# Will this change to a Trainium2 kernel pass its check?

The kernel runs 3 model parts in a row (vith, minicpm2, bitnet) on the 8 cores of one Trainium2 chip. It is written with Tile and Bass and kept as a source tree under src/, which a build step joins into one file. The check builds it, runs it in the instruction-level simulator with the race detector on, and compares the outputs with a reference. The source before the change passes.

## The change

~~~diff
--- a/src/bitnet/cache.py
+++ b/src/bitnet/cache.py
@@ -1,6 +1,6 @@
 from src.bitnet.config import E, PAIRS
 from src.common import transpose
-from src.common.group import BULK
+from src.common.group import MIDDLE
 from src.common.kit import ALU
 from src.common.weave_cost import pe
 def turn(k):
@@ -9,7 +9,7 @@
     k.kept["b.kT"] = kT
     for n, first in enumerate(range(0, PAIRS, 8)):
         count = min(8, PAIRS - first)
-        ps = transpose.blocks(k, BULK, [kn[:, p // 2, E * (p % 2) : E * (p % 2) + E] for p in range(first, first + count)])
+        ps = transpose.blocks(k, MIDDLE, [kn[:, p // 2, E * (p % 2) : E * (p % 2) + E] for p in range(first, first + count)])
         to = kT[:, 128 * first : 128 * (first + count)].rearrange("e (m p r) -> e m r p", p=128, r=2)
         transpose.copy(k, "act" if n % 2 else "dve", to, ps[:].rearrange("e (m r) p -> e m r p", r=2))
         yield pe(count, 128)
--- a/src/common/down.py
+++ b/src/common/down.py
@@ -15,8 +15,8 @@
             yield pe(c.tiles, 2 * c.e)
         x = k.traffic.piece([got[n]])
         x.scatter(got[n][:], part[:], "R (S u) (o f) -> S (o u) R f", o=8)
-        x.arrive(g.n == 1)
-    yield Wait(LANDED if g.n == 1 else BIG)
+        x.arrive(g.leads)
+    yield Wait(LANDED if g.leads else BIG)
 def sum_shares(k, c, g, x1):
     nc, got = k.nc, k.kept[f"{c.tag}.got{g.tag}"]
     y = k.kept[f"{c.tag}.y{g.tag}"] = k.sbuf(f"{c.tag}.y{g.tag}", [128, g.n, c.e])
@@ -26,7 +26,7 @@
             nc.tensor.matmul(ps[:], k.ident[:], got[t][:, r, :], start=r == 0, stop=r == 7)
         nc.vector.scalar_tensor_tensor(out=y[:, t, :], in0=ps[:], scalar=c.branch, in1=x1[:, t, :], op0=ALU.mult, op1=ALU.add)
         yield pe(8, c.e)
-def deliver(k, c, g, out):
+def deliver(k, c, g, n):
     whole = k.traffic.whole[c.tag]
     y, lo = k.kept[f"{c.tag}.y{g.tag}"], 128 * g.first
     rows = whole[lo : lo + g.tokens, :]
@@ -35,7 +35,7 @@
         owner.gather_rows(x, rows[128 * t : 128 * t + 128, :], y[:, t, :])
     x.arrive()
     for l in range(2):
-        to, from_ = owner.eighths(out[lo : lo + g.tokens, :], False), owner.eighths(rows, True)
+        to, from_ = owner.eighths(k.outs[n][lo : lo + g.tokens, :], False), owner.eighths(rows, True)
         k.nc.sync.dma_start(out=to[:, :, l, :], in_=from_[:, :, l, :])
     yield 0.0
 
--- a/src/common/exchange.py
+++ b/src/common/exchange.py
@@ -1,10 +1,10 @@
 from contextlib import contextmanager
 from src.common.weave_cost import LANDED
 CHIP = [list(range(8))]
-PIECES = 34
+PIECES = 38
 OWN_TIME = 1.7
 HELD_BACK = 9
-SLOTS = {"f": (7680, 6144), "b": (9216, 9216)}
+SLOTS = {"f": (7680, 6144), "m": (6144, 6144), "l": (3072, 3072)}
 HELD = {"x": 3072}
 WHOLE = {"v": (512, 1280), "m": (512, 1536)}
 _BYTES = {**{f"{c}{n}": size for c, sizes in SLOTS.items() for n, size in enumerate(sizes)}, **HELD}
--- a/src/common/group.py
+++ b/src/common/group.py
@@ -12,6 +12,9 @@
     def n(self):
         return len(self.tiles)
     @property
+    def leads(self):
+        return self.tag == "f"
+    @property
     def first(self):
         return self.tiles[0]
     @property
@@ -19,5 +22,7 @@
         return 128 * len(self.tiles)
 ALL = Group("a", (0, 1, 2, 3), (0, 1, 2, 3, 4, 5, 6, 7))
 FAST = Group("f", (0,), (0, 1, 2))
-BULK = Group("b", (1, 2, 3), (3, 4, 5, 6, 7))
+MIDDLE = Group("m", (1, 2), (3, 4, 5))
+LAST = Group("l", (3,), (6, 7))
+GROUPS = (FAST, MIDDLE, LAST)
 
--- a/src/common/owner.py
+++ b/src/common/owner.py
@@ -10,7 +10,7 @@
     k.kept[f"{c.tag}.mixg{g.tag}"] = mixg
     x = k.traffic.piece([mixg])
     x.scatter(mixg[:], mix[:], "R (S u) i f -> S (R u) i f")
-    x.arrive(g.n == 1)
+    x.arrive(g.leads)
 def turned_mix(k, c, g):
     mz, mixg = k.kept[f"{c.tag}.mz{g.tag}"], k.kept[f"{c.tag}.mixg{g.tag}"]
     for t in range(g.n):
@@ -39,7 +39,7 @@
     out = k.kept[key][:, 8 * t : 8 * t + 8, :]
     x = k.traffic.piece([out])
     x.gather(out, hT[:].rearrange("p f u -> p (f u)"), "R p c -> S p R c")
-    x.arrive(g.n == 1)
+    x.arrive(g.leads)
 def tokens(g, gathered, f):
     return gathered[:, :, 16 * f : 16 * f + 16]
 def gather_rows(x, out, rows):
--- a/src/minicpm2/mlp.py
+++ b/src/minicpm2/mlp.py
@@ -6,7 +6,7 @@
 def run(k, g):
     yield from k.stream.need("m.wg", "m.wu", "m.wdown")
     nc, h, ws = k.nc, k.kept[f"m.h2g{g.tag}"], (k.kept["m.wg"], k.kept["m.wu"])
-    yield Wait(LANDED if g.n == 1 else BIG)
+    yield Wait(LANDED if g.leads else BIG)
     hid = k.sbuf(f"m.hid{g.tag}", [128, MT, g.tokens])
     for m in range(MT):
         both = []
--- a/src/minicpm2/plan.py
+++ b/src/minicpm2/plan.py
@@ -1,7 +1,7 @@
-from src.common.group import BULK, FAST
+from src.common.group import GROUPS
 from src.minicpm2.config import COLS, D, KT, MINE, MT, WIDTH
 E = D // 8
-BOTH = lambda s: (f"{s}.f", f"{s}.b")
+ALL = lambda s: tuple(f"{s}.{g.tag}" for g in GROUPS)
 def _group(g):
     t, n = g.tag, g.n
     enter, qkv, att, mid, mlp = ((f"m.{s}.{t}",) for s in ("in", "qkv", "att", "mid", "mlp"))
@@ -11,7 +11,7 @@
         *[(f"m.{s}{j}{t}", n * b, qkv) for s, b in (("raw", 256), ("ra", 512), ("rb", 512)) for j in range(2)], (f"m.vT{t}", n * 256, qkv),
         (f"m.negmax{t}", n * MINE * 2, att), (f"m.rs{t}", MINE * 4, att), *[(f"m.p{j}{t}", 4 * MINE * 256, att) for j in range(2)],
         (f"m.mix{t}", n * COLS * 2, mlp), (f"m.mixg{t}", n * E * 2, mid), (f"m.mz{t}", n * KT * 96, mid),
-        (f"m.x1{t}", n * E * 4, ("b.norm",) if t == "f" else ("m.out.b",)),
+        (f"m.x1{t}", n * E * 4, ("b.norm",) if t == "f" else (f"m.out.{t}",)),
         (f"m.n2s{t}", 2 * n * 4, mid), (f"m.n2j{t}", E * 4, mid), (f"m.n2h{t}", n * E * 2, mid),
         *[(f"m.h2T{t}{i}", KT * 32, (f"out.m{t}",)) for i in range(n)],
         *[(f"m.silu{j}{t}", n * 512, mlp) for j in range(2)], (f"m.hid{t}", MT * n * 256, mlp),
@@ -19,11 +19,11 @@
         (f"m.y{t}", n * E * 2, ("end",)),
     ]
 REGIONS = [
-    *[(f"m.w{n}", KT * c * 2, BOTH("m.qkv")) for n, c in (("q", COLS), ("k", WIDTH), ("v", WIDTH))],
-    *[(f"m.{n}{s}", 4 * w * 2, ("turns",)) for n in ("cos", "sin") for s, w in (("", 32), ("4", 128))], ("m.turn", 2048, BOTH("m.qkv")),
-    ("m.q", 4 * MINE * 256, BOTH("m.att")), ("m.k", 1024, BOTH("m.att")), ("m.v", 4 * (WIDTH + 1) * 2, BOTH("m.att")),
-    ("m.wo", KT * D * 2, BOTH("m.mid")),
-    ("m.wg", KT * 960, BOTH("m.mlp")), ("m.wu", KT * 960, BOTH("m.mlp")), ("m.wdown", MT * D * 2, BOTH("m.mlp")),
-    *_group(FAST), *_group(BULK),
+    *[(f"m.w{n}", KT * c * 2, ALL("m.qkv")) for n, c in (("q", COLS), ("k", WIDTH), ("v", WIDTH))],
+    *[(f"m.{n}{s}", 4 * w * 2, ("turns",)) for n in ("cos", "sin") for s, w in (("", 32), ("4", 128))], ("m.turn", 2048, ALL("m.qkv")),
+    ("m.q", 4 * MINE * 256, ALL("m.att")), ("m.k", 1024, ALL("m.att")), ("m.v", 4 * (WIDTH + 1) * 2, ALL("m.att")),
+    ("m.wo", KT * D * 2, ALL("m.mid")),
+    ("m.wg", KT * 960, ALL("m.mlp")), ("m.wu", KT * 960, ALL("m.mlp")), ("m.wdown", MT * D * 2, ALL("m.mlp")),
+    *[r for g in GROUPS for r in _group(g)],
 ]
 
--- a/src/minicpm2/qkv.py
+++ b/src/minicpm2/qkv.py
@@ -27,7 +27,7 @@
 def run(k, g):
     nc, h = k.nc, k.kept[f"m.h1g{g.tag}"]
     yield from k.stream.need("m.wq", "m.wk", "m.wv", "m.turn")
-    yield Wait(LANDED if g.n == 1 else BIG)
+    yield Wait(LANDED if g.leads else BIG)
     wq, wk, wv = (k.kept[f"m.w{n}"] for n in "qkv")
     for t, parts in ((1, ((0, wq, 128), (64, wk, 0))), (0, ((0, wq, 0), (64, wq, 64)))):
         ps = k.bank(g, [128, g.tokens])
--- a/src/minicpm2/rotation.py
+++ b/src/minicpm2/rotation.py
@@ -1,5 +1,5 @@
 from src.common import transpose
-from src.common.group import BULK
+from src.common.group import MIDDLE
 from src.common.kit import ALU
 def load(k):
     for name in ("cos", "sin"):
@@ -14,6 +14,6 @@
         nc.gpsimd.tensor_scalar(out=raw["sin"][:, :, j, :], in0=raw["sin"][:, :, j, :], scalar1=-1.0, scalar2=None, op0=ALU.mult)
     turn = k.kept["m.turn"] = k.sbuf("m.turn", [128, 2, 512])
     for n, name in enumerate(("cos", "sin")):
-        ps = transpose.blocks(k, BULK, [raw[name][:, i, :, :].rearrange("p j e -> p (j e)") for i in range(4)])
+        ps = transpose.blocks(k, MIDDLE, [raw[name][:, i, :, :].rearrange("p j e -> p (j e)") for i in range(4)])
         transpose.copy(k, "act", turn[:, n, :], ps[:].rearrange("p i t -> p (i t)"))
 
--- a/src/schedule.py
+++ b/src/schedule.py
@@ -1,3 +1,4 @@
+from functools import partial
 from src.bitnet import attention as b_attention
 from src.bitnet import cache as b_cache
 from src.bitnet import config as b_config
@@ -8,7 +9,7 @@
 from src.bitnet import qkv as b_qkv
 from src.bitnet import weights as b_weights
 from src.common import consts, down, exchange, owner, widen
-from src.common.group import BULK, FAST
+from src.common.group import FAST, GROUPS, LAST, MIDDLE
 from src.common.weave import weave
 from src.minicpm2 import attention as m_attention
 from src.minicpm2 import config as m_config
@@ -33,7 +34,7 @@
 OWN_BYTES = 2 * sum(n // 8 for _, n in OWN_ROWS)
 ALWAYS = [("c.ident", 256), ("c.ident32", 512), ("c.ones", 256), ("c.cols", 512), ("c.eps", 32), ("c.masks", 512), ("c.swap", 256),
           ("c.unit", 512), ("c.own", OWN_BYTES), ("c.widen", 10 * 256), ("c.packed", 4 * sum(n // 128 for _, n in PACKED))]
-LONG = ["b.turn", "m.turn", "m.q", "m.k", "m.v", "v.mzf", "v.mzb", "v.xresf", "v.xresb", "v.qk", "v.v"]
+LONG = ["b.turn", "m.turn", "m.q", "m.k", "m.v", *[f"v.{n}{g.tag}" for g in GROUPS for n in ("mz", "xres")], "v.qk", "v.v"]
 FIRST = [("c.cols16", 256), ("c.eighths", OWN_BYTES), ("c.spread", 256), ("c.packed16", 2 * sum(n // 128 for _, n in PACKED))]
 REGIONS = [*[(n, b, ("end",)) for n, b in ALWAYS], *[(n, b, ("prepare",)) for n, b in FIRST], *v_plan.REGIONS, *m_plan.REGIONS, *b_plan.REGIONS, *exchange.REGIONS]
 def _start(k):
@@ -47,7 +48,7 @@
     columns = consts.load_columns(k, "c.cols", COLUMNS, k.nc.gpsimd)
     m_rotation.load(k)
     k.packed.update(consts.packed_columns(k, "c.packed", PACKED, k.nc.gpsimd))
-    for g in (FAST, BULK):
+    for g in GROUPS:
         owner.blank_mix(k, v_config.CFG, g)
     m_qkv.prepare(k)
     k.kept["widen"] = widen.prepare(k, "c.widen", v_config.D, m_config.D)
@@ -57,37 +58,35 @@
     k.kept["prepare"] = own, columns
 def _prepare(k):
     own, columns = k.kept["prepare"]
-    k.own = consts.own_rows(k, BULK, OWN_ROWS, own)
+    k.own = consts.own_rows(k, MIDDLE, OWN_ROWS, own)
     v_weights.residual(k)
-    k.cols = consts.columns(k, "c.cols", BULK, *columns)
+    k.cols = consts.columns(k, "c.cols", MIDDLE, *columns)
     yield 0.5
 def _prepare_rotations(k):
     b_cache.rotation(k)
     m_rotation.prepare(k)
     yield 1.0
-F, B = (FAST,), (BULK,)
 LOG = False
 LEAD = [
-    ("v.att.f", v_attention.run, F), ("v.mid.f", v_mid.run, F), ("v.mlp.f", v_mlp.run, F),
-    ("m.in.f", m_enter.run, F), ("m.qkv.f", m_qkv.run, F), ("m.att.f", m_attention.run, F), ("m.mid.f", m_mid.run, F), ("m.mlp.f", m_mlp.run, F),
+    ("v.att.f", v_attention.run, (FAST,)), ("v.mid.f", v_mid.run, (FAST,)), ("v.mlp.f", v_mlp.run, (FAST,)),
+    ("m.in.f", m_enter.run, (FAST,)), ("m.qkv.f", m_qkv.run, (FAST,)), ("m.att.f", m_attention.run, (FAST,)),
+    ("m.mid.f", m_mid.run, (FAST,)), ("m.mlp.f", m_mlp.run, (FAST,)),
     ("b.norm", b_norm.run, ()), ("b.qkv", b_qkv.run, ()), ("b.attn", b_attention.run, ()), ("b.oproj", b_oproj.run, ()),
     ("b.up", b_mlp.up, ()), ("b.down", b_mlp.down, ()),
 ]
-FILL = [
-    ("prepare", _prepare, ()), ("v.att.b", v_attention.run, B), ("turns", _prepare_rotations, ()), ("v.mid.b", v_mid.run, B),
-    ("v.mlp.b", v_mlp.run, B), ("m.in.b", m_enter.run, B),
-    ("b.keys", b_cache.turn, ()), ("m.qkv.b", m_qkv.run, B), ("m.att.b", m_attention.run, B),
-    ("out.vf", down.deliver, None), ("out.vb", down.deliver, None),
-    ("m.mid.b", m_mid.run, B), ("m.mlp.b", m_mlp.run, B), ("m.out.b", m_mlp.out, B),
-    ("out.mf", down.deliver, None), ("out.mb", down.deliver, None),
-]
+def _fill(g, before, between):
+    t, a = g.tag, (g,)
+    return [
+        *before, (f"v.att.{t}", v_attention.run, a), (f"v.mid.{t}", v_mid.run, a), (f"v.mlp.{t}", v_mlp.run, a), (f"m.in.{t}", m_enter.run, a),
+        *between, (f"m.qkv.{t}", m_qkv.run, a), (f"m.att.{t}", m_attention.run, a), (f"m.mid.{t}", m_mid.run, a), (f"m.mlp.{t}", m_mlp.run, a),
+        (f"m.out.{t}", m_mlp.out, a), (f"out.m{t}", down.deliver, (m_config.CFG, g, 1)),
+    ]
+MIDDLE_CHAIN = _fill(MIDDLE, [("prepare", _prepare, ())], [("b.keys", b_cache.turn, ()), ("out.vf", down.deliver, (v_config.CFG, FAST, 0))])
+LAST_CHAIN = _fill(LAST, [("turns", _prepare_rotations, ())], [("out.vm", down.deliver, (v_config.CFG, MIDDLE, 0)), ("out.vl", down.deliver, (v_config.CFG, LAST, 0))])
+LAST_CHAIN.append(("out.mf", down.deliver, (m_config.CFG, FAST, 1)))
 LOADS = [*v_weights.LOADS, *m_weights.LOADS, *b_weights.LOADS]
-OUT = {"out.vf": (v_config.CFG, FAST, 0), "out.vb": (v_config.CFG, BULK, 0), "out.mf": (m_config.CFG, FAST, 1), "out.mb": (m_config.CFG, BULK, 1)}
-def _made(k, stage, function, args):
-    if args is None:
-        c, g, n = OUT[stage]
-        return stage, lambda: function(k, c, g, k.outs[n])
-    return stage, lambda: function(k, *args)
+def _chain(k, stages):
+    return [(stage, partial(function, k, *args)) for stage, function, args in stages]
 def run(k):
     log = []
     def over(stage):
@@ -96,7 +95,7 @@
     with k.tc.manual_schedule(), exchange.traffic(k):
         _start(k)
         over("start")
-        weave([[_made(k, *s) for s in LEAD], [_made(k, *s) for s in FILL]], over, k.stream.pump, v_start.SPAN, log)
+        weave([_chain(k, c) for c in (LEAD, MIDDLE_CHAIN, LAST_CHAIN)], over, k.stream.pump, v_start.SPAN, log)
     if LOG:
         print(log)
 
--- a/src/vith/mlp.py
+++ b/src/vith/mlp.py
@@ -6,7 +6,7 @@
 def run(k, g):
     yield from k.stream.need("v.wup", "v.wdown")
     nc, h, w = k.nc, k.kept[f"v.h2g{g.tag}"], k.kept["v.wup"]
-    yield Wait(LANDED if g.n == 1 else BIG)
+    yield Wait(LANDED if g.leads else BIG)
     hid = k.sbuf(f"v.hid{g.tag}", [128, MT, g.tokens])
     for m in range(MT):
         ps = k.bank(g, [128, g.tokens])
--- a/src/vith/plan.py
+++ b/src/vith/plan.py
@@ -1,7 +1,7 @@
-from src.common.group import BULK, FAST
+from src.common.group import GROUPS
 from src.vith.config import COLS, D, KT, MINE, MT, WIDTH
 E = D // 8
-BOTH = lambda s: (f"{s}.f", f"{s}.b")
+ALL = lambda s: tuple(f"{s}.{g.tag}" for g in GROUPS)
 def _group(g):
     t, n = g.tag, g.n
     att, mid, mlp = ((f"{s}.{t}",) for s in ("v.att", "v.mid", "v.mlp"))
@@ -22,8 +22,8 @@
     *[(f"v.hT{i}", 2 * D, ("start",)) for i in range(4)],
     *[(f"v.w{n}", KT * COLS * 2, ("start",)) for n in "qkv"], ("v.bv", COLS * 2, ("start",)), ("v.xres", 4 * E * 2, ("prepare",)),
     *[(f"v.tok{i}", 2 * COLS * 2, ("start",)) for i in range(2)],
-    ("v.qk", 4 * 1024, BOTH("v.att")), ("v.v", 4 * MINE * (WIDTH + 1) * 2, BOTH("v.att")),
-    ("v.wo", KT * D * 2, BOTH("v.mid")), ("v.wup", KT * MT * 256, BOTH("v.mlp")), ("v.wdown", MT * D * 2, BOTH("v.mlp")),
-    *_group(FAST), *_group(BULK),
+    ("v.qk", 4 * 1024, ALL("v.att")), ("v.v", 4 * MINE * (WIDTH + 1) * 2, ALL("v.att")),
+    ("v.wo", KT * D * 2, ALL("v.mid")), ("v.wup", KT * MT * 256, ALL("v.mlp")), ("v.wdown", MT * D * 2, ALL("v.mlp")),
+    *[r for g in GROUPS for r in _group(g)],
 ]
 
--- a/src/vith/weights.py
+++ b/src/vith/weights.py
@@ -1,5 +1,5 @@
 import concourse.bass as bass
-from src.common.group import BULK, FAST, place
+from src.common.group import GROUPS, place
 from src.common.kit import ALU, F32
 from src.common.stream import Load
 from src.vith.config import CFG
@@ -18,7 +18,7 @@
         nc.gpsimd.dma_start(out=raw[at : at + 16, :, :], in_=src)
 def residual(k):
     nc, e, raw = k.nc, CFG.e, k.kept["v.xres"]
-    for g in (FAST, BULK):
+    for g in GROUPS:
         t = k.kept[f"v.xres{g.tag}"] = k.sbuf(f"v.xres{g.tag}", [128, g.n, e], F32)
         bias = k.own["vith_b_o"].unsqueeze(1).to_broadcast([128, g.n, e])
         nc.gpsimd.tensor_tensor(out=t[:], in0=raw[:, g.first : g.first + g.n, :], in1=bias, op=ALU.add)
~~~

## Review

The change splits the three-tile BULK group into MIDDLE and LAST and runs three chains instead of two. It rewrites SLOTS and PIECES of the exchange file. The question is how slots, pieces, semaphores and the whole buffers are placed and counted there.

~~~text
$ cat -n src/common/exchange.py | sed -n '1,80p'
1	from contextlib import contextmanager
2	from src.common.weave_cost import LANDED
3	CHIP = [list(range(8))]
4	PIECES = 34
5	OWN_TIME = 1.7
6	HELD_BACK = 9
7	SLOTS = {"f": (7680, 6144), "b": (9216, 9216)}
8	HELD = {"x": 3072}
9	WHOLE = {"v": (512, 1280), "m": (512, 1536)}
10	_BYTES = {**{f"{c}{n}": size for c, sizes in SLOTS.items() for n, size in enumerate(sizes)}, **HELD}
11	REGIONS = [(f"x.{name}", size, ("end",)) for name, size in _BYTES.items()]
12	class Traffic:
13	    def __init__(self, k):
14	        self.k, self.taken, self.open, self.turn = k, 0, [], dict.fromkeys(SLOTS, 1)
15	        self.slots = {name: k.sbuf(f"x.{name}", [128, size // 2]) for name, size in _BYTES.items()}
16	        self.whole = {name: k.nc.dram_tensor(f"{name}_whole", list(shape), k.bf16) for name, shape in WHOLE.items()}
17	        self.outs = [*(t[:] for t in self.slots.values()), *(t[:, :] for t in self.whole.values())]
18	    def receive(self, chain, shapes):
19	        self.turn[chain] = turn = 1 - self.turn[chain]
20	        views, at = [], 0
21	        for shape in shapes:
22	            n = 1
23	            for m in shape[1:]:
24	                n *= m
25	            view = self.slots[f"{chain}{turn}"][:, at : at + n]
26	            views.append(view if len(shape) == 2 else view.rearrange("p (a b) -> p a b", a=shape[1]))
27	            at += (n + 15) // 16 * 16
28	        return views
29	    def piece(self, outs):
30	        one = Piece(self.k, self.handle, *self.handle.sems[2 * self.taken : 2 * self.taken + 2], list(outs))
31	        self.taken += 1
32	        self.open.append(one)
33	        if len(self.open) > HELD_BACK:
34	            self.open.pop(0).settle()
35	        return one
36	    def give_back(self, regions):
37	        late = [one for one in self.open if any(one.reads(r) for r in regions)]
38	        for one in late:
39	            one.settle()
40	        self.open = [one for one in self.open if one not in late]
41	    def close(self):
42	        for one in self.open:
43	            one.settle()
44	class Piece:
45	    def __init__(self, k, handle, landed, sent, outs):
46	        self.k, self.handle, self.landed, self.sent, self.outs = k, handle, landed, sent, outs
47	        self.due, self.sources, self.each = 0, [], k.nc.gpsimd.remote_dma_broadcast_local_sem_inc
48	    def _send(self, out, in_, **word):
49	        self.due += self.handle.remote_dma_broadcast_einops(out, in_, remote_sem=self.landed, local_sem=self.sent, **word)
50	        self.sources.append(in_)
51	    def gather(self, out, in_, pattern, **sizes):
52	        self._send(out, in_, repeat=pattern, sizes=sizes or None)
53	    def scatter(self, out, in_, pattern, **sizes):
54	        self._send(out, in_, rearrange=pattern, sizes=sizes or None)
55	    def arrive(self, lead=False):
56	        self.handle.wait_inc(self.landed, self.due, acquire=self.outs)
57	        if lead:
58	            self.k.stream.hold(self.outs[0], LANDED)
59	        else:
60	            self.k.stream.busy(OWN_TIME * len(self.sources))
61	    def settle(self):
62	        self.handle.wait_inc(self.sent, len(self.sources) * self.each, acquire_for_writing=self.sources, block_collective=True)
63	    def reads(self, region):
64	        return any(s.tensor.name.startswith(region.replace(".", "_") + "_") for s in self.sources)
65	@contextmanager
66	def traffic(k):
67	    k.traffic = Traffic(k)
68	    with k.tc.collective(replica_groups=CHIP, shared_outs=k.traffic.outs, sems=2 * PIECES) as k.traffic.handle:
69	        yield
70	        k.traffic.close()
~~~

Exchange lines 13 to 43 show slots sized per chain in bytes and given out by receive. The question here is where weave takes a step from a chain, and how it chooses between two or three chains.

~~~text
$ cat -n src/common/weave.py | sed -n '1,80p'
1	class Wait:
2	    def __init__(self, us):
3	        self.us = us
4	class _Chain:
5	    def __init__(self, stages, over, now):
6	        self.stages, self.over, self.ready, self.name, self.steps = list(stages), over, now, None, None
7	    @property
8	    def alive(self):
9	        return self.steps is not None or bool(self.stages)
10	    def step(self, now):
11	        if self.steps is None:
12	            self.name, make = self.stages.pop(0)
13	            self.steps = make()
14	        try:
15	            got = next(self.steps)
16	        except StopIteration:
17	            self.steps = None
18	            self.over(self.name)
19	            return now
20	        if isinstance(got, Wait):
21	            self.ready = now + got.us
22	            return now
23	        self.ready = now + got
24	        return self.ready
25	def weave(chains, over, tick, now, log=None):
26	    chains = [_Chain(c, over, now) for c in chains]
27	    while alive := [c for c in chains if c.alive]:
28	        ready = [c for c in alive if c.ready <= now]
29	        if not ready:
30	            now = min(c.ready for c in alive)
31	            continue
32	        tick(now)
33	        now = ready[0].step(now)
34	        if log is not None:
35	            log.append((round(now, 1), ready[0].name))
36	    return now
~~~

Weave lines 25 to 36 show that the first ready chain in list order takes the step, on a modelled clock, so emission order is set by list order, Waits and step costs. Hazard one is that LAST reads the m.k and m.v columns of MIDDLE before they are written. The question is what qkv.py writes.

~~~text
$ cat -n src/minicpm2/qkv.py | sed -n '1,60p'
1	from src.common import owner, transpose
2	from src.common.kit import ALU, F32
3	from src.common.weave import Wait
4	from src.common.weave_cost import LANDED, BIG, OUT, pe
5	from src.minicpm2.config import AUG, KT, MINE, WIDTH
6	def prepare(k):
7	    nc = k.nc
8	    q, kk = k.sbuf("m.q", [128, 4, MINE, 128]), k.sbuf("m.k", [128, 512])
9	    nc.gpsimd.memset(kk[AUG : AUG + 1, :], 1.0)
10	    v = k.sbuf("m.v", [128, 4, WIDTH + 1])
11	    nc.gpsimd.memset(v[:, :, WIDTH : WIDTH + 1], 1.0)
12	    k.kept.update({"m.q": q, "m.k": kk, "m.v": v})
13	def _rotated(k, g, t, ps):
14	    nc, cols = k.nc, slice(128 * g.first, 128 * g.first + g.tokens)
15	    raw = k.sbuf(f"m.raw{t}{g.tag}", [128, g.tokens])
16	    nc.scalar.copy(out=raw[:], in_=ps[:])
17	    swapped = k.bank(g, [128, g.tokens])
18	    nc.tensor.matmul(swapped[:], k.swap[:], raw[:], start=True, stop=True)
19	    a, b = (k.sbuf(f"m.r{c}{t}{g.tag}", [128, g.tokens], F32) for c in "ab")
20	    nc.vector.tensor_tensor(out=a[:], in0=raw[:], in1=k.kept["m.turn"][:, 0, cols], op=ALU.mult)
21	    nc.vector.tensor_tensor(out=b[:], in0=swapped[:], in1=k.kept["m.turn"][:, 1, cols], op=ALU.mult)
22	    for j in range(2):
23	        head, rows = 2 * t + j, slice(64 * j, 64 * j + 64)
24	        to = k.kept["m.k"][:WIDTH, cols] if head == MINE else k.kept["m.q"][:WIDTH, g.first : g.first + g.n, head, :]
25	        two = [x[rows, :] if head == MINE else x[rows, :].rearrange("p (i t) -> p i t", t=128) for x in (a, b)]
26	        nc.vector.tensor_tensor(out=to, in0=two[0], in1=two[1], op=ALU.add)
27	def run(k, g):
28	    nc, h = k.nc, k.kept[f"m.h1g{g.tag}"]
29	    yield from k.stream.need("m.wq", "m.wk", "m.wv", "m.turn")
30	    yield Wait(LANDED if g.n == 1 else BIG)
31	    wq, wk, wv = (k.kept[f"m.w{n}"] for n in "qkv")
32	    for t, parts in ((1, ((0, wq, 128), (64, wk, 0))), (0, ((0, wq, 0), (64, wq, 64)))):
33	        ps = k.bank(g, [128, g.tokens])
34	        for f in range(KT):
35	            for row, w, c in parts:
36	                nc.tensor.matmul(ps[row : row + 64, :], w[:, f, c : c + 64], owner.tokens(g, h, f), start=f == 0, stop=f == KT - 1)
37	            if f == 5:
38	                yield pe(6, g.tokens)
39	        yield pe(6, g.tokens)
40	        _rotated(k, g, t, ps)
41	    ps = k.bank(g, [128, g.tokens])
42	    for f in range(KT):
43	        nc.tensor.matmul(ps[:WIDTH, :], wv[:, f, :], owner.tokens(g, h, f), start=f == 0, stop=f == KT - 1)
44	    vT = k.sbuf(f"m.vT{g.tag}", [128, g.tokens])
45	    nc.scalar.copy(out=vT[:WIDTH, :], in_=ps[:WIDTH, :])
46	    yield pe(KT, g.tokens)
47	    pt = transpose.blocks(k, g, [vT[:WIDTH, 128 * i : 128 * i + 128] for i in range(g.n)], rows=WIDTH)
48	    transpose.copy(k, "dve", k.kept["m.v"][:, g.first : g.first + g.n, 0:WIDTH], pt[:])
~~~

qkv.py 24 and 48 write m.k and m.v for the tiles of the group alone. The question is which key tiles LAST reads in attention, and how its Waits are set with g.n == 1.

~~~text
$ cat -n src/minicpm2/attention.py | sed -n '1,45p'
1	from src.common import owner, softmax
2	from src.common.kit import ACT
3	from src.common.weave import Wait
4	from src.common.weave_cost import OUT, pe
5	from src.minicpm2.config import AUG, CFG, MINE, SCALE, WIDTH
6	def run(k, g):
7	    nc, q, kk, v = k.nc, k.kept["m.q"], k.kept["m.k"], k.kept["m.v"]
8	    yield Wait(OUT)
9	    negmax = k.sbuf(f"m.negmax{g.tag}", [128, g.n, MINE])
10	    mix = k.sbuf(f"m.mix{g.tag}", [128, g.n, MINE * WIDTH])
11	    for t, i in enumerate(g.tiles):
12	        n = 128 * i + 128
13	        for h in range(MINE):
14	            ps = k.bank(g, [128, 512])
15	            nc.tensor.matmul(ps[:, :n], q[:WIDTH, i, h, :], kk[:WIDTH, :n], start=True, stop=False)
16	            nc.tensor.matmul(ps[:, 128 * i : n], k.ident[:], k.masks[:, 0, :], start=False, stop=True)
17	            softmax.negated_max(k, negmax[:, t, h : h + 1], ps[:, :n])
18	            yield pe(2, n // 2 + 64)
19	        yield Wait(OUT if g.n == 1 else 0.3)
20	        softmax.max_row(k, g, AUG, q[AUG : AUG + 1, i, :, :], negmax[:, t, :])
21	    yield Wait(OUT)
22	    for t, i in enumerate(g.tiles):
23	        p = k.sbuf(f"m.p{t % 2}{g.tag}", [128, 4, MINE, 128])
24	        for j in range(i + 1):
25	            ps = k.bank(g, [128, MINE, 128])
26	            nc.tensor.matmul(ps[:], kk[: AUG + 1, 128 * j : 128 * j + 128], q[: AUG + 1, i, :, :], start=True, stop=i != j)
27	            if i == j:
28	                nc.tensor.matmul(ps[:], k.ident[:], k.masks[:, 1:2, :].to_broadcast([128, MINE, 128]), start=False, stop=True)
29	            nc.scalar.activation(out=p[:, j, :, :], in_=ps[:], func=ACT.Exp, scale=SCALE)
30	            yield pe(1 + (i == j), 384)
31	        yield Wait(OUT if g.n == 1 else 0.6)
32	        ps = k.bank(g, [128, MINE, WIDTH + 1])
33	        for h in range(MINE):
34	            for j in range(i + 1):
35	                nc.tensor.matmul(ps[:, h, :], p[:, j, h, :], v[:, j, :], start=j == 0, stop=j == i)
36	        softmax.normalized(k, f"m.rs{g.tag}", mix[:, t, :].rearrange("p (h e) -> p h e", h=MINE), ps, MINE, WIDTH)
37	        yield pe(MINE * (i + 1), WIDTH)
38	    owner.send_mix(k, CFG, g, mix)
~~~

Exchange lines 18 to 28 alternate two slots of a chain at each receive. Hazard two is a slot too small for its shapes. The question is what owner.py receives per tile and in which order.

~~~text
$ cat -n src/common/owner.py | sed -n '1,60p'
1	from src.common.kit import ALU, F32
2	from src.common.weave_cost import pe
3	def blank_mix(k, c, g):
4	    t = k.kept[f"{c.tag}.mz{g.tag}"] = k.sbuf(f"{c.tag}.mz{g.tag}", [128, c.kt, g.n, 48])
5	    k.nc.gpsimd.memset(t[:], 0.0)
6	def turn(k, c, out, rows):
7	    k.nc.vector.transpose(out=out.rearrange("p (l b) u -> p b l u", l=2), in_=rows.rearrange("p (e b) -> p b e", b=c.nb))
8	def send_mix(k, c, g, mix):
9	    [mixg] = k.traffic.receive(g.tag, [[128, g.n, c.e]])
10	    k.kept[f"{c.tag}.mixg{g.tag}"] = mixg
11	    x = k.traffic.piece([mixg])
12	    x.scatter(mixg[:], mix[:], "R (S u) i f -> S (R u) i f")
13	    x.arrive(g.n == 1)
14	def turned_mix(k, c, g):
15	    mz, mixg = k.kept[f"{c.tag}.mz{g.tag}"], k.kept[f"{c.tag}.mixg{g.tag}"]
16	    for t in range(g.n):
17	        turn(k, c, mz[:, :, t, 16:32], mixg[:, t, :])
18	    return mz
19	def output_product(k, c, g, mz, w, residual, sums=None):
20	    nc = k.nc
21	    x1 = k.kept[f"{c.tag}.x1{g.tag}"] = k.sbuf(f"{c.tag}.x1{g.tag}", [128, g.n, c.e], F32)
22	    for t in range(g.n):
23	        ps = k.bank(g, [128, c.e])
24	        for f in range(c.kt):
25	            for half in range(2):
26	                for j in range(4):
27	                    at = c.e * (4 * half + j)
28	                    first, last = f == half == 0, f == c.kt - 1 and half == 1
29	                    nc.tensor.matmul(ps[32 * j : 32 * j + 32, :], mz[:, f, t, 16 - 16 * half : 48 - 16 * half], w[:, f, at : at + c.e], start=first, stop=last)
30	        kw = {} if sums is None else {"accum_out": sums[:, t : t + 1]}
31	        nc.vector.scalar_tensor_tensor(out=x1[:, t, :], in0=ps[:], scalar=c.branch, in1=residual[:, t, :], op0=ALU.mult, op1=ALU.add, **kw)
32	        yield pe(8 * c.kt, 40)
33	def gather_turned(k, c, g, name, t, h):
34	    key = f"{c.tag}.{name}g{g.tag}"
35	    if t == 0:
36	        [k.kept[key]] = k.traffic.receive(g.tag, [[128, g.n * 8, c.kt * 16]])
37	    hT = k.sbuf(f"{c.tag}.{name}T{g.tag}{t}", [128, c.kt, 16])
38	    turn(k, c, hT[:], h)
39	    out = k.kept[key][:, 8 * t : 8 * t + 8, :]
40	    x = k.traffic.piece([out])
41	    x.gather(out, hT[:].rearrange("p f u -> p (f u)"), "R p c -> S p R c")
42	    x.arrive(g.n == 1)
43	def tokens(g, gathered, f):
44	    return gathered[:, :, 16 * f : 16 * f + 16]
45	def gather_rows(x, out, rows):
46	    x.gather(out, rows, "R (o u) f -> S (R u) (o f)", o=8)
47	def eighths(rows, in_place_order):
48	    return rows.rearrange("t (j l c) -> t j l c" if in_place_order else "t (l j c) -> t j l c", j=4, l=2)
~~~

In down.py the change replaces g.n == 1 by g.leads for arrive and Wait. The question is how many pieces and bytes scatter_shares and deliver use per group.

~~~text
$ cat -n src/common/down.py | sed -n '1,45p'
1	from src.common import owner, transpose
2	from src.common.kit import ALU
3	from src.common.weave import Wait
4	from src.common.weave_cost import BIG, LANDED, pe
5	def scatter_shares(k, c, g, hid, w):
6	    got = k.kept[f"{c.tag}.got{g.tag}"] = k.traffic.receive(g.tag, [[128, 8, c.e]] * g.n)
7	    for n, i in enumerate(g.tiles):
8	        part = k.sbuf(f"{c.tag}.part{i}", [128, c.d])
9	        for j in range(4):
10	            ps = k.bank(g, [128, 2, c.e])
11	            for m in range(c.tiles):
12	                columns = w[: c.rows, m, :].rearrange("p (l j c) -> p j l c", l=2, j=4)[:, j]
13	                k.nc.tensor.matmul(ps[:], hid[: c.rows, m, 128 * n : 128 * n + 128], columns, start=m == 0, stop=m == c.tiles - 1)
14	            transpose.copy(k, "act" if j % 2 else "dve", part[:, 2 * c.e * j : 2 * c.e * (j + 1)], ps[:].rearrange("p l c -> p (l c)"))
15	            yield pe(c.tiles, 2 * c.e)
16	        x = k.traffic.piece([got[n]])
17	        x.scatter(got[n][:], part[:], "R (S u) (o f) -> S (o u) R f", o=8)
18	        x.arrive(g.n == 1)
19	    yield Wait(LANDED if g.n == 1 else BIG)
20	def sum_shares(k, c, g, x1):
21	    nc, got = k.nc, k.kept[f"{c.tag}.got{g.tag}"]
22	    y = k.kept[f"{c.tag}.y{g.tag}"] = k.sbuf(f"{c.tag}.y{g.tag}", [128, g.n, c.e])
23	    for t in range(g.n):
24	        ps = k.bank(g, [128, c.e])
25	        for r in range(8):
26	            nc.tensor.matmul(ps[:], k.ident[:], got[t][:, r, :], start=r == 0, stop=r == 7)
27	        nc.vector.scalar_tensor_tensor(out=y[:, t, :], in0=ps[:], scalar=c.branch, in1=x1[:, t, :], op0=ALU.mult, op1=ALU.add)
28	        yield pe(8, c.e)
29	def deliver(k, c, g, out):
30	    whole = k.traffic.whole[c.tag]
31	    y, lo = k.kept[f"{c.tag}.y{g.tag}"], 128 * g.first
32	    rows = whole[lo : lo + g.tokens, :]
33	    x = k.traffic.piece([rows])
34	    for t in range(g.n):
35	        owner.gather_rows(x, rows[128 * t : 128 * t + 128, :], y[:, t, :])
36	    x.arrive()
37	    for l in range(2):
38	        to, from_ = owner.eighths(out[lo : lo + g.tokens, :], False), owner.eighths(rows, True)
39	        k.nc.sync.dma_start(out=to[:, :, l, :], in_=from_[:, :, l, :])
40	    yield 0.0
~~~

Attention lines 15, 26 and 35 read m.k and m.v of all earlier tiles, so m.att.l needs m.qkv.m emitted first, and nothing in qkv or attention checks it. The question is how stream.py makes a chain wait for a load.

~~~text
$ cat -n src/common/stream.py | sed -n '1,80p'
1	from src.common.weave import Wait
2	RING = 20
3	PART = 330_000
4	AHEAD = 4
5	SPARE = 27 * 1024
6	RATE = 250_000
7	EARLY = 4.0
8	class Load:
9	    def __init__(self, region, kind, *args, **more):
10	        self.region, self.kind, self.args, self.more = region, kind, args, more
11	class Stream:
12	    def __init__(self, k, loads):
13	        self.k, self.count, self.pending = k, 0, list(loads)
14	        self.ring = [k.tc.alloc_semaphore(f"load{n}") for n in range(RING)]
15	        self.clock, self.now, self.ready = 0.0, 0.0, {}
16	    def pump(self, now, until=None):
17	        self.now = now
18	        while self.clock <= (now + EARLY if until is None else until):
19	            if not self.pending or not self.k.arena.fits(self.pending[0].region, SPARE):
20	                return
21	            x = self.pending.pop(0)
22	            tile, parts = getattr(self, x.kind)(x.region, *x.args, **x.more)
23	            self.send(tile, parts)
24	            size = 0
25	            for out, _ in parts:
26	                size += 2 * out.shape[0] * out.shape[1] * out.shape[2]
27	            self.clock = max(self.clock, now) + size / RATE
28	            self.k.kept[x.region], self.ready[x.region] = tile, self.clock + 2.0
29	    def hold(self, buffer, us):
30	        self.clock = max(self.clock, self.now + us)
31	        sp = self.k.nc.sync
32	        sp.keepalive_nop([sp.lower_ap(buffer)])
33	    def busy(self, us):
34	        self.clock = max(self.clock, self.now) + us
35	    def need(self, *regions):
36	        while any(r not in self.k.kept for r in regions):
37	            yield Wait(0.5)
38	        late = max(self.ready.get(r, 0.0) for r in regions) - self.now
39	        if late > 0:
40	            yield Wait(late)
41	    def send(self, tile, parts):
42	        sp, first = self.k.nc.sync, self.count
43	        assert len(parts) <= RING - AHEAD
44	        self.count += len(parts)
45	        done = {(self.ring[n % RING], 16): [tile] for n in range(first, self.count)}
46	        with self.k.tc.tile_critical(name=f"load_{first}", done=done):
47	            for n, (out, in_) in enumerate(parts, first):
48	                m = n - AHEAD
49	                if m >= first:
50	                    sp.wait_ge(self.ring[m % RING], 16)
51	                elif m >= 0:
52	                    sp.wait_ge(self.ring[m % RING], 16 * (m // RING + 1))
53	                sp.dma_start(out=out, in_=in_).then_inc(self.ring[n % RING], 16)
54	    def by_core(self, region, name, rows, tiles):
55	        w = self.k.ins[name]
56	        t = self._tile(region, [rows, 8 * tiles, w.shape[1]])
57	        src = w[:, :].rearrange("(r p m) c -> p r m c", p=rows, m=tiles)
58	        return t, [(t[:rows, tiles * r : tiles * r + tiles, :], src[:, r, :, :]) for r in range(8)]
59	    def keys(self, region, name):
60	        rows = self.k.ins[name][:, :, :, :].rearrange("j h s e -> (j h s) e")
61	        return self._whole(region, rows.rearrange("(m p r) e -> p m (r e)", p=128, r=2))
62	    def values(self, region, name):
63	        return self._whole(region, self.k.ins[name][:, :, :, :].rearrange("j h s e -> s (j h) e"))
64	    def natural(self, region, name, rows=128):
65	        return self._whole(region, self.k.ins[name][:, :].rearrange("(t p) c -> p t c", p=rows))
66	    def packed(self, region, name):
67	        return self._whole(region, self.k.ins[name][:, :].rearrange("(p t) c -> p t c", p=128))
68	    def grouped(self, region, name):
69	        w = self.k.ins[name]
70	        d, n = w.shape
71	        nb = d // 256
72	        t, parts = self._tile(region, [128, 2 * nb, n]), []
73	        for l in range(2):
74	            src = w[d // 2 * l : d // 2 * (l + 1), :].rearrange("(p b) c -> p b c", b=nb)
75	            parts += self._by_tiles(t[:, nb * l : nb * l + nb, :], src)
76	        return t, parts
77	    def _whole(self, region, src):
78	        t = self._tile(region, list(src.shape))
79	        return t, self._by_tiles(t[: src.shape[0]], src)
80	    def _tile(self, region, shape):
~~~

The old filling chain has b.keys between m.in and m.qkv, and the change keeps it in the MIDDLE chain alone. The question is whether cache.py waits on a load there.

~~~text
$ cat -n src/bitnet/cache.py | sed -n '1,40p'
1	from src.bitnet.config import E, PAIRS
2	from src.common import transpose
3	from src.common.group import BULK
4	from src.common.kit import ALU
5	from src.common.weave_cost import pe
6	def turn(k):
7	    yield from k.stream.need("b.kn")
8	    kn, kT = k.kept["b.kn"], k.arena.tile("b.kT", [128, PAIRS * 128], k.bf16, top=True)
9	    k.kept["b.kT"] = kT
10	    for n, first in enumerate(range(0, PAIRS, 8)):
11	        count = min(8, PAIRS - first)
12	        ps = transpose.blocks(k, BULK, [kn[:, p // 2, E * (p % 2) : E * (p % 2) + E] for p in range(first, first + count)])
13	        to = kT[:, 128 * first : 128 * (first + count)].rearrange("e (m p r) -> e m r p", p=128, r=2)
14	        transpose.copy(k, "act" if n % 2 else "dve", to, ps[:].rearrange("e (m r) p -> e m r p", r=2))
15	        yield pe(count, 128)
16	def rotation(k):
17	    nc = k.nc
18	    turn = k.kept["b.turn"] = k.sbuf("b.turn", [128, 128])
19	    cos, sin = k.cols["bitnet_cos"], k.cols["bitnet_sin"]
20	    nc.vector.tensor_scalar(out=turn[:], in0=k.ident[:], scalar1=cos, scalar2=None, op0=ALU.mult)
21	    nc.vector.tensor_scalar(out=turn[0:64, 64:128], in0=k.ident[0:64, 0:64], scalar1=sin[0:64, :], scalar2=None, op0=ALU.mult)
22	    nc.vector.tensor_scalar(out=turn[64:128, 0:64], in0=k.ident[64:128, 64:128], scalar1=sin[64:128, :], scalar2=-1.0, op0=ALU.mult, op1=ALU.mult)
~~~

Cache line 7 makes b.keys wait on b.kn, which lies in the b loads; LOADS in schedule.py puts these after v and m loads. So MIDDLE may stall before m.qkv.m while LAST runs on. The question is the load order, costs and dimensions.

~~~text
$ grep -rnE '^(D|E|KT|MT|COLS|WIDTH|MINE|PAIRS|AUG|CFG|SPAN|LANDED|BIG|OUT|H|HC|QC|NQ|BATCH|X1)\b.*=|Load\(|^LANDED|[A-Z], [A-Z0-9, ]+ = [0-9]' src
src/minicpm2/config.py:3:D, HEADS, WIDTH, HIDDEN = 1536, 24, 64, 3840
src/minicpm2/config.py:4:KT = D // 128
src/minicpm2/config.py:5:MINE = 3
src/minicpm2/config.py:6:COLS = MINE * WIDTH
src/minicpm2/config.py:7:MT, ROWS = 4, 120
src/minicpm2/config.py:8:SCALE, BRANCH = 0.125, 0.194
src/minicpm2/config.py:9:AUG = 64
src/minicpm2/config.py:10:CFG = Prompt("m", D, ROWS, MT, BRANCH)
src/minicpm2/plan.py:3:E = D // 8
src/minicpm2/weights.py:4:    *[Load(f"m.w{n}", "grouped", f"minicpm2_w_{n}") for n in "qkv"], Load("m.wo", "grouped", "minicpm2_w_o"),
src/minicpm2/weights.py:5:    Load("m.wg", "grouped", "minicpm2_w_gate"), Load("m.wu", "grouped", "minicpm2_w_up"),
src/minicpm2/weights.py:6:    Load("m.wdown", "natural", "minicpm2_w_down", rows=ROWS),
src/schedule.py:85:OUT = {"out.vf": (v_config.CFG, FAST, 0), "out.vb": (v_config.CFG, BULK, 0), "out.mf": (m_config.CFG, FAST, 1), "out.mb": (m_config.CFG, BULK, 1)}
src/common/weave_cost.py:1:LANDED = 7.0
src/common/weave_cost.py:2:BIG = 10.0
src/common/weave_cost.py:3:OUT = 1.2
src/vith/config.py:3:D, HEADS, WIDTH, HIDDEN = 1280, 16, 80, 5120
src/vith/config.py:4:KT = D // 128
src/vith/config.py:5:MINE = HEADS // 8
src/vith/config.py:6:COLS = MINE * WIDTH
src/vith/config.py:7:MT = HIDDEN // 8 // 128
src/vith/config.py:9:AUG = 96
src/vith/config.py:10:CFG = Prompt("v", D, 128, MT, 1.0)
src/vith/start.py:6:SPAN = 30.0
src/vith/plan.py:3:E = D // 8
src/vith/weights.py:7:    *[Load(f"v.w{n}", "packed", f"vith_w_{n}") for n in "qkv"], Load("v.wo", "grouped", "vith_w_o"),
src/vith/weights.py:8:    Load("v.wup", "grouped", "vith_w_up"), Load("v.wdown", "natural", "vith_w_down"),
src/bitnet/config.py:2:D, KT, BATCH, MINE = 2560, 20, 96, 12
src/bitnet/config.py:3:KV, GROUP, E = 5, 4, 128
src/bitnet/config.py:5:QC, KC = D // 8, KV * E // 8
src/bitnet/config.py:7:HIDDEN, HC, ROWS = 3456, 432, 108
src/bitnet/config.py:8:PAIRS = MINE * KV
src/bitnet/config.py:9:HALVES, HJ = 2, 6
src/bitnet/config.py:12:X1 = 1536
src/bitnet/plan.py:2:NQ = HEADS * MINE
src/bitnet/attention.py:7:NQ = HEADS * MINE
src/bitnet/weights.py:4:    Load("b.kn", "keys", "bitnet_k_past"), *[Load(f"b.w{n}", "packed", f"bitnet_w_{n}") for n in "qkv"],
src/bitnet/weights.py:5:    Load("b.v", "values", "bitnet_v_past"), Load("b.wo", "natural", "bitnet_w_o"),
src/bitnet/weights.py:6:    Load("b.wg", "packed", "bitnet_w_gate"), Load("b.wu", "packed", "bitnet_w_up"), Load("b.wd", "by_core", "bitnet_w_down", ROWS, 4),
~~~

b.kn (15360 bytes plus 27648 spare) likely fits only once v.wup and v.wdown go at the end of v.mlp.l. Whether LAST then reaches m.att.l before MIDDLE ends m.qkv.m is open. Attention reads of m.k columns that no earlier instruction wrote would be the failure. The libraries decide how it shows. The question is which files of lib/ name uninitialised or unwritten reads.

~~~text
$ grep -rnE 'uninit|unwritten|never written|not written|before it (is|was) written|Uninit|stale' lib/concourse
(library or docs, not printed)
~~~

The lib grep pointed to timeline_sim.py 176 and 287, a switch for unwritten reads. The question is whether that switch is on.

~~~text
$ grep -rnE 'check_uninitialized|initialized memory|initialized read|no writer|never been written|without a prior write|read before' lib/concourse
(library or docs, not printed)
~~~

The uninitialised-read switch is on by default in bass_interp_rust.pyi 453. After v.mlp.l, LAST has m.in.l, out.vm and out.vl before m.qkv.l. The question is whether enter.py adds any Wait of its own or a dependence on another group.

~~~text
$ cat -n src/minicpm2/enter.py | sed -n '1,14p'
1	from src.common import down, norms, owner, widen
2	from src.common.weave import Wait
3	from src.common.weave_cost import OUT
4	from src.minicpm2.config import CFG, D
5	from src.vith.config import CFG as VITH
6	def run(k, g):
7	    owner.blank_mix(k, CFG, g)
8	    yield from down.sum_shares(k, VITH, g, k.kept[f"v.x1d{g.tag}"])
9	    x = k.kept[f"m.x{g.tag}"] = k.sbuf(f"m.x{g.tag}", [128, g.n, CFG.e])
10	    for t in range(g.n):
11	        widen.widen(k, g, k.kept["widen"], k.kept[f"v.y{g.tag}"][:, t, :], x[:, t, :])
12	        yield 0.6
13	    yield Wait(OUT)
14	    yield from norms.own_rms(k, g, "m.n1", x, k.own["minicpm2_g_a"], D, lambda t, h: owner.gather_turned(k, CFG, g, "h1", t, h))
~~~

enter.py waits OUT once and needs no other group. The remaining question is whether the run shows m.att.l reading m.k and m.v columns of MIDDLE before m.qkv.m writes them.

## Verdict

1. The change splits BULK (tiles 1 to 3) into MIDDLE (1, 2) and LAST (3), each its own chain. m.att.l reads m.k and m.v of tiles 0 to 3 (minicpm2/attention.py 15, 26, 35); m.qkv.m writes tiles 1 and 2 (qkv.py 24, 48).
2. Before, one FILL chain ran m.qkv.b before m.att.b. Now no line read ties m.att.l to m.qkv.m; weave.py 25 to 36 orders them by modelled time.
3. MIDDLE stops at b.keys until b.kn is loaded (cache.py 7), and b.kn comes after the v and m loads. With 15360 bytes plus 27648 spare, b.kn likely fits only after v.mlp.l frees v.wup and v.wdown, then takes 60*256*128/250000 = 7.9, plus 2.0 (stream.py 27, 28). m.qkv.m then waits BIG, 10. LAST has the short m.in.l, out.vm, out.vl and m.qkv.l with one BIG, so likely reaches m.att.l first.
4. Slots: LAST needs at most 8*12*16*2 = 3072 bytes, MIDDLE 6144; they fit. Semaphores: BULK 19 pieces become 14 + 9 = 23, four more, and PIECES rises by four. Region names carry the tags.
5. Still open: the exact arena total, HELD_BACK settling with three chains, and how the simulator reports the read. The unwritten columns weigh most: a read of unwritten SBUF, whose check is on by default.

Forecast: bad read.

## The check

~~~text
tile_stack_vith_minicpm2_bitnet.py: 43 modules, 1476 lines
E   concourse.bass_interp.WorkerFailure: Worker process crashed during simulation: 1 (exit code 1), 2 (exit code 1), 3 (exit code 1), 4 (exit code 1), 7 (exit code 1), 8 (exit code 1)
E   Worker 1 raised RuntimeError: Attempt to read data for sbuf tensor m_k_37_380 (id: 42) accessed memory that's partially uninitialized [len(self.mem_ids) = 263]
E   caused by RuntimeError: in instruction I-2579: OpDebugInfo(OpDebugInfoData { op_name: None, tensorizer_id: None, filename: Some("tile_stack_vith_minicpm2_bitnet.py"), lineno: Some(941), bass_funcname: Some("minicpm2_attention__run"), kernel_name: Some("test_tile_stack_vith_minicpm2_bitnet:timed_kernel"), 
E   (The other workers' errors are in this exception's `raised`, and on stderr.)
1 failed
~~~

## Finding the cause

The run answered that m.att.l or m.att.m reads m.k before it is wholly written: sbuf tensor m_k_37_380 is partially uninitialized in minicpm2_attention__run. The question is which instruction and which source line check.log gives.

~~~text
$ grep -rnE 'uninitialized|attention|m_k_37|I-2579|m_mixl|m_negmax' check.log
17:RuntimeError: in instruction I-2579: OpDebugInfo(OpDebugInfoData { op_name: None, tensorizer_id: None, filename: Some("tile_stack_vith_minicpm2_bitnet.py"), lineno: Some(941), bass_funcname: Some("minicpm2_attention__run"), kernel_name: Some("test_tile_stack_vith_minicpm2_bitnet:ti
33:RuntimeError: Attempt to read data for sbuf tensor m_k_37_380 (id: 42) accessed memory that's partially uninitialized [len(self.mem_ids) = 263]
35:RuntimeError: in instruction I-2579: OpDebugInfo(OpDebugInfoData { op_name: None, tensorizer_id: None, filename: Some("tile_stack_vith_minicpm2_bitnet.py"), lineno: Some(941), bass_funcname: Some("minicpm2_attention__run"), kernel_name: Some("test_tile_stack_vith_minicpm2_bitnet:ti
51:RuntimeError: Attempt to read data for sbuf tensor m_k_37_380 (id: 42) accessed memory that's partially uninitialized [len(self.mem_ids) = 263]
53:RuntimeError: in instruction I-2579: OpDebugInfo(OpDebugInfoData { op_name: None, tensorizer_id: None, filename: Some("tile_stack_vith_minicpm2_bitnet.py"), lineno: Some(941), bass_funcname: Some("minicpm2_attention__run"), kernel_name: Some("test_tile_stack_vith_minicpm2_bitnet:ti
69:RuntimeError: Attempt to read data for sbuf tensor m_k_37_380 (id: 42) accessed memory that's partially uninitialized [len(self.mem_ids) = 263]
71:RuntimeError: in instruction I-2579: OpDebugInfo(OpDebugInfoData { op_name: None, tensorizer_id: None, filename: Some("tile_stack_vith_minicpm2_bitnet.py"), lineno: Some(941), bass_funcname: Some("minicpm2_attention__run"), kernel_name: Some("test_tile_stack_vith_minicpm2_bitnet:ti
87:RuntimeError: Attempt to read data for sbuf tensor m_k_37_380 (id: 42) accessed memory that's partially uninitialized [len(self.mem_ids) = 263]
89:RuntimeError: in instruction I-2579: OpDebugInfo(OpDebugInfoData { op_name: None, tensorizer_id: None, filename: Some("tile_stack_vith_minicpm2_bitnet.py"), lineno: Some(941), bass_funcname: Some("minicpm2_attention__run"), kernel_name: Some("test_tile_stack_vith_minicpm2_bitnet:ti
105:RuntimeError: Attempt to read data for sbuf tensor m_k_37_380 (id: 42) accessed memory that's partially uninitialized [len(self.mem_ids) = 263]
107:RuntimeError: in instruction I-2579: OpDebugInfo(OpDebugInfoData { op_name: None, tensorizer_id: None, filename: Some("tile_stack_vith_minicpm2_bitnet.py"), lineno: Some(941), bass_funcname: Some("minicpm2_attention__run"), kernel_name: Some("test_tile_stack_vith_minicpm2_bitnet:t
123:RuntimeError: Attempt to read data for sbuf tensor m_k_37_380 (id: 42) accessed memory that's partially uninitialized [len(self.mem_ids) = 263]
138:E   Worker 1 raised RuntimeError: Attempt to read data for sbuf tensor m_k_37_380 (id: 42) accessed memory that's partially uninitialized [len(self.mem_ids) = 263]
[cut]
~~~

The message names m_k but the group was not printed with it. A guard on the written keys would use names in kept. The question is whether src/ already has such a name, and which lines write or test m.k and m.v.

~~~text
$ grep -rnE 'm\.kv|m\.k"|m\.v"|\.kept\.(pop|clear)|del k\.kept|in k\.kept|in self\.k\.kept' src
src/minicpm2/plan.py:24:    ("m.q", 4 * MINE * 256, ALL("m.att")), ("m.k", 1024, ALL("m.att")), ("m.v", 4 * (WIDTH + 1) * 2, ALL("m.att")),
src/minicpm2/attention.py:7:    nc, q, kk, v = k.nc, k.kept["m.q"], k.kept["m.k"], k.kept["m.v"]
src/minicpm2/qkv.py:8:    q, kk = k.sbuf("m.q", [128, 4, MINE, 128]), k.sbuf("m.k", [128, 512])
src/minicpm2/qkv.py:10:    v = k.sbuf("m.v", [128, 4, WIDTH + 1])
src/minicpm2/qkv.py:12:    k.kept.update({"m.q": q, "m.k": kk, "m.v": v})
src/minicpm2/qkv.py:24:        to = k.kept["m.k"][:WIDTH, cols] if head == MINE else k.kept["m.q"][:WIDTH, g.first : g.first + g.n, head, :]
src/minicpm2/qkv.py:48:    transpose.copy(k, "dve", k.kept["m.v"][:, g.first : g.first + g.n, 0:WIDTH], pt[:])
src/schedule.py:37:LONG = ["b.turn", "m.turn", "m.q", "m.k", "m.v", *[f"v.{n}{g.tag}" for g in GROUPS for n in ("mz", "xres")], "v.qk", "v.v"]
src/common/stream.py:36:        while any(r not in self.k.kept for r in regions):
~~~

The verdict run left open which chain stood where. The changed schedule now lies in src/. The question is whether its MIDDLE and LAST chains put m.qkv.m, b.keys, m.qkv.l and m.att.l as the diff showed.

~~~text
$ cat -n src/schedule.py | sed -n '65,100p'
65	def _prepare_rotations(k):
66	    b_cache.rotation(k)
67	    m_rotation.prepare(k)
68	    yield 1.0
69	LOG = False
70	LEAD = [
71	    ("v.att.f", v_attention.run, (FAST,)), ("v.mid.f", v_mid.run, (FAST,)), ("v.mlp.f", v_mlp.run, (FAST,)),
72	    ("m.in.f", m_enter.run, (FAST,)), ("m.qkv.f", m_qkv.run, (FAST,)), ("m.att.f", m_attention.run, (FAST,)),
73	    ("m.mid.f", m_mid.run, (FAST,)), ("m.mlp.f", m_mlp.run, (FAST,)),
74	    ("b.norm", b_norm.run, ()), ("b.qkv", b_qkv.run, ()), ("b.attn", b_attention.run, ()), ("b.oproj", b_oproj.run, ()),
75	    ("b.up", b_mlp.up, ()), ("b.down", b_mlp.down, ()),
76	]
77	def _fill(g, before, between):
78	    t, a = g.tag, (g,)
79	    return [
80	        *before, (f"v.att.{t}", v_attention.run, a), (f"v.mid.{t}", v_mid.run, a), (f"v.mlp.{t}", v_mlp.run, a), (f"m.in.{t}", m_enter.run, a),
81	        *between, (f"m.qkv.{t}", m_qkv.run, a), (f"m.att.{t}", m_attention.run, a), (f"m.mid.{t}", m_mid.run, a), (f"m.mlp.{t}", m_mlp.run, a),
82	        (f"m.out.{t}", m_mlp.out, a), (f"out.m{t}", down.deliver, (m_config.CFG, g, 1)),
83	    ]
84	MIDDLE_CHAIN = _fill(MIDDLE, [("prepare", _prepare, ())], [("b.keys", b_cache.turn, ()), ("out.vf", down.deliver, (v_config.CFG, FAST, 0))])
85	LAST_CHAIN = _fill(LAST, [("turns", _prepare_rotations, ())], [("out.vm", down.deliver, (v_config.CFG, MIDDLE, 0)), ("out.vl", down.deliver, (v_config.CFG, LAST, 0))])
86	LAST_CHAIN.append(("out.mf", down.deliver, (m_config.CFG, FAST, 1)))
87	LOADS = [*v_weights.LOADS, *m_weights.LOADS, *b_weights.LOADS]
88	def _chain(k, stages):
89	    return [(stage, partial(function, k, *args)) for stage, function, args in stages]
90	def run(k):
91	    log = []
92	    def over(stage):
93	        k.arena.over(stage, k.traffic.give_back)
94	    k.arena.reserve([n for n, *_ in (*exchange.REGIONS, *ALWAYS)] + LONG)
95	    with k.tc.manual_schedule(), exchange.traffic(k):
96	        _start(k)
97	        over("start")
98	        weave([_chain(k, c) for c in (LEAD, MIDDLE_CHAIN, LAST_CHAIN)], over, k.stream.pump, v_start.SPAN, log)
99	    if LOG:
100	        print(log)
~~~

The logged workers all stop at I-2579 in minicpm2_attention__run on m_k_37_380, though the log does not print the group; schedule.py 84 and 85 keep b.keys before m.qkv.m and no guard before m.att.l. The question is whether tying attention to the earlier groups' qkv cures the read.

The message names m_k, partly uninitialized, read in minicpm2_attention__run. For tile i, attention.py 15 reads columns 0 to 128*i+128 of m.k; for LAST that is all 512, of which m.qkv.m writes 128 to 383 (qkv.py 14 and 24). The split in schedule.py 84 and 85 puts m.qkv.m behind b.keys in MIDDLE_CHAIN, which waits for b.kn (cache.py 7), while LAST_CHAIN has no such wait. The weave emits whichever chain is ready, and neither qkv.py nor attention.py makes LAST wait for MIDDLE. Thus m.att.l was likely emitted before m.qkv.m, so the order of the program offers no write to wait on. The old FILL had tiles 1 to 3 in one m.qkv.b before m.att.b. The patch marks the end of each group's qkv and makes attention need its own and all earlier marks.

~~~diff
--- a/src/minicpm2/attention.py
+++ b/src/minicpm2/attention.py
@@ -1,10 +1,12 @@
 from src.common import owner, softmax
+from src.common.group import GROUPS
 from src.common.kit import ACT
 from src.common.weave import Wait
 from src.common.weave_cost import OUT, pe
 from src.minicpm2.config import AUG, CFG, MINE, SCALE, WIDTH
 def run(k, g):
     nc, q, kk, v = k.nc, k.kept["m.q"], k.kept["m.k"], k.kept["m.v"]
+    yield from k.stream.need(*[f"m.kv{o.tag}" for o in GROUPS if o.first <= g.first])
     yield Wait(OUT)
     negmax = k.sbuf(f"m.negmax{g.tag}", [128, g.n, MINE])
     mix = k.sbuf(f"m.mix{g.tag}", [128, g.n, MINE * WIDTH])
--- a/src/minicpm2/qkv.py
+++ b/src/minicpm2/qkv.py
@@ -46,4 +46,5 @@
     yield pe(KT, g.tokens)
     pt = transpose.blocks(k, g, [vT[:WIDTH, 128 * i : 128 * i + 128] for i in range(g.n)], rows=WIDTH)
     transpose.copy(k, "dve", k.kept["m.v"][:, g.first : g.first + g.n, 0:WIDTH], pt[:])
+    k.kept[f"m.kv{g.tag}"] = True
 
~~~

The kernel likely passes: m.att.l is emitted after m.qkv.m, so its reads of m.k and m.v follow the writes and Tile orders them. The remaining risk is that LAST, held longer, keeps regions placed and an arena placement or a load runs short of room.

~~~text
tile_stack_vith_minicpm2_bitnet.py: 43 modules, 1479 lines
Relative error of output 0 in the simulator: 3.726e-03
Relative error of output 1 in the simulator: 4.159e-03
Relative error of output 2 in the simulator: 7.263e-03
1 passed
~~~

The fix was run again with one part left out at a time (lines of the changed kernel):
- src/minicpm2/attention.py:2: needed; without it: E   NameError: name 'GROUPS' is not defined
- src/minicpm2/attention.py:8: needed; without it: E   concourse.bass_interp.WorkerFailure: Worker process crashed during simulation: 2 (exit code 1), 3 (exit code 1), 4 (exit code 1), 6 (exit code 1), 7 (exit code 1)
- src/minicpm2/qkv.py:49: needed; without it: 

## Why

The change splits BULK into MIDDLE (tiles 1 and 2) and LAST (tile 3), run as separate chains in src/schedule.py. For tile 3, src/minicpm2/attention.py reads all 512 columns of m.k, of which MIDDLE's qkv writes 128 to 383, and neither attention.py nor qkv.py made LAST wait for that stage. The changed kernel failed in minicpm2_attention__run because m_k_37_380 was partially uninitialized; the printed message does not name the group. With a mark set at the end of qkv.py and needed in attention.py the kernel passed; without the need line workers crashed again. That MIDDLE fell behind at b.keys is likely, but the runs do not isolate it.

In these runs, the check passed where the qkv of tiles 1 and 2 came earlier in tile 3's own chain or was awaited through a mark, and failed where it stood in another chain and was not awaited.

Read before the verdict: src/common/exchange.py:1-80, src/common/weave.py:1-80, src/minicpm2/qkv.py:1-60, src/minicpm2/attention.py:1-45, src/common/owner.py:1-60, src/common/down.py:1-45, src/common/stream.py:1-80, src/bitnet/cache.py:1-40, src/minicpm2/enter.py:1-14.
